# Will this change to a Trainium2 kernel pass its check?

The kernel runs 4 model parts in a row (lintf, samvit, mingru, tinystar) on the 8 cores of one Trainium2 chip. It is written with Tile and Bass and kept as a source tree under src/, which a build step joins into one file. The check builds it, runs it in the instruction-level simulator with the race detector on, and compares the outputs with a reference. The source before the change passes.

## The change

~~~diff
--- a/src/common/consts.py
+++ b/src/common/consts.py
@@ -4,7 +4,7 @@
 FIRST, LAST = "l_attend", "t_sum"
 PLAN = pack("const", 0, (FIRST, LAST), [
     ("ident", (128, 128), BF16),
-    ("flip", (32, 224), BF16),
+    ("flip", (128, 224), BF16),
     ("eps", (128, 2), F32),
     ("ones", (128, 1), BF16),
     ("stat", (128, 2, 6), F32),
--- a/src/common/norm.py
+++ b/src/common/norm.py
@@ -13,6 +13,7 @@
         m = dve.after(ready).bn_stats(stat[:rows, i, :], part)
     m = dve.after(m).bn_aggr(mean[:rows, :], stat[:rows, : len(chunks), :])
     mark = root_of(p, root[:rows, :], mean[:rows, 1:2], 1.0, eps, m)
+    p.steps = (m, mark)
     if negated is None:
         return mark
     return [mark, dve.after(m).tensor_scalar(negated[:rows, :], mean[:rows, 0:1], -1.0, None, ALU.mult)]
--- a/src/lintf/mix.py
+++ b/src/lintf/mix.py
@@ -52,6 +52,8 @@
     residual(p)
     spin(p, 4, 5)
     state = summed(p, states)
+    spin(p, 4, 1)
     mT = ratio(p, q, state)
+    spin(p, 4, 1)
     return chain(p, p.bank[RESIDUAL].ap, rows_by(p.t("l.mT"), p.t("l.wo"), ALL), [mT, p.stream.mark("l.wo")], part="next")
 
--- a/src/lintf/mlp.py
+++ b/src/lintf/mlp.py
@@ -7,10 +7,13 @@
 from src.common.warm import spin
 from src.lintf import config as C
 from src.lintf.mix import ALL, RESIDUAL
-def norm(p, x1):
+def norm(p, x1, gap):
     t, cols, bank = p.t, p.t("l.cols"), p.bank[RESIDUAL]
     root = statistics(p, bank.ap, [ALL], t("stat"), t("mean"), t("root")[:, 0:1], C.EPS, x1)
     p.act.engine.preload_act_table(FN.Gelu_apprx_tanh)
+    gap()
+    spin(p, 4, 2, after=p.steps[0])
+    spin(p, 4, 2, after=p.steps[1])
     xn = centred(p, t("l.xn"), bank.ap, t("mean"), t("root")[:, 0:1], root)
     bank.free = xn
     low, high = turn(p, t("l.xn"), (4, 5), (FOUR[0:2], FOUR[2:4]), xn)
@@ -22,12 +25,12 @@
                        C.column(cols, C.NORM_M, k, C.GAIN), C.column(cols, C.NORM_M, k, C.BIAS), turned)
         p.bank[b].free = m
         marks.append(m)
+    spin(p, 6, 3, after=high)
     return marks
-def stage(p, x1):
+def stage(p, x1, gap):
     t, bank = p.t, p.bank[RESIDUAL]
-    p.stream.unpark("s.vec", "s.rows")
-    spin(p, 4, 6)
-    h2 = norm(p, x1)
+    spin(p, 4, 2)
+    h2 = norm(p, x1, gap)
     hid = up_gelu(p, t("l.hid"), t("l.h2T"), t("l.up"), t("l.cols"), C.BIAS_UP, (0, 1, 2, 3), h2, [p.stream.mark("l.up0", "l.up1", "l.up2", "l.up3")] * 4, plain=True)
     steps = [(t("l.hid")[:, j, :], t("l.down")[:, j, :], hid[j], p.stream.mark(f"l.down{j // 8}")) for j in range(16)]
     m = chain(p, bank.ap, [bias_row(p, t("l.rows"), C.ROW_DOWN, ALL, 128)] + steps, bank.free, part="next")
--- a/src/mingru/windows.py
+++ b/src/mingru/windows.py
@@ -6,7 +6,7 @@
 N = C.OWN
 def prepare(p):
     t, ident = p.t, p.t("ident")
-    p.pool.tensor_tensor(t("m.fold"), ident[:, 0:64], ident[:, 64:128], ALU.add)
+    p.pool.after(p.empty).tensor_tensor(t("m.fold"), ident[:, 0:64], ident[:, 64:128], ALU.add)
     p.pool.tensor_copy(t("m.order")[:, 0 : C.CRIT], ident[:N, C.REST : C.ROWS])
     return p.pool.tensor_copy(t("m.order")[:, C.CRIT : C.ROWS], ident[:N, 0 : C.REST])
 def ahead(p):
--- a/src/samvit/attend.py
+++ b/src/samvit/attend.py
@@ -8,6 +8,9 @@
 from src.samvit import config as C
 EVEN, ODD = 5, 6
 Q_BANKS, K_BANKS = (2, 3, 7), (0, 1, 2)
+def empty(p):
+    m = p.pool.memset(p.t("s.hank")[32:64, :, :], 0.0)
+    p.empty = p.pool.after(m).memset(p.t("s.hank")[64:128, :, :], 0.0)
 def ahead(p):
     parts = [(p.t("s.wide"), JOINED), (p.t("s.wide"), SIX), (p.t("s.tall"), [slice(0, 128)]), (p.t("s.bias"), hidden(12))]
     columns(p, p.t("s.cols"), parts, 1, p.stream.mark("s.vec"), p.act)
@@ -18,15 +21,15 @@
 def position_bias(p, par):
     t, bank = p.t, p.bank[(EVEN, ODD)[par]]
     steps = [(t("flip")[:, c : c + 128], t("s.hank")[:, par::2, c : c + 128]) for c in range(0, 128, 32)]
-    chain(p, bank.ap[:, 0:384], steps, [bank.free, p.stream.mark("s.hank")], part="first")
+    chain(p, bank.ap[:, 0:384], steps, [bank.free, p.empty, p.stream.mark("s.hank")], part="first")
 def norm(p, side, rows):
     t, cols = p.t, p.t("s.cols")
     x = t("l.pair")[:, bass.ds(side, 1), :]
     root = statistics(p, x, [(slice(None), c) for c in C.CHUNKS], t("stat"), t("mean"), t("root")[:, 0:1], C.EPS, rows)
     xn = centred(p, t("s.xn")[:, 0:512].rearrange("p (a f) -> p a f", a=1), x, t("mean"), t("root")[:, 0:1], root)
     p.dve.tensor_copy(t("s.x"), x)
-    position_bias(p, 1)
-    spin(p, 4, 2)
+    spin(p, 4, 2, after=rows)
+    spin(p, 4, 2, after=p.steps[0])
     turned = turn(p, t("s.xn")[:, 0:512], (1, 0), (REPEATED[4:6], REPEATED[0:4]), xn)[::-1]
     marks = []
     for lane, bank, tiles in ((p.dve, 0, range(0, 4)), (p.act, 1, range(4, 6))):
@@ -35,7 +38,7 @@
                        C.column(cols, C.TILES_A, i, C.GAIN_A), C.column(cols, C.TILES_A, i, C.BIAS_A), turned[bank])
         p.bank[bank].free = m
         marks.append(m)
-    position_bias(p, 0)
+    spin(p, 4, 3, after=turned)
     return marks
 def project(p, hT):
     t, cols = p.t, p.t("s.cols")
--- a/src/samvit/loads.py
+++ b/src/samvit/loads.py
@@ -10,11 +10,11 @@
     pick = lambda a: halves[bass.ds(a, 1), :, :, :].rearrange("a p k n -> (a p) k n")
     up, down = tiled(i("w_up")), tiled(i("w_down"))
     small = [
-        Batch("s.vec", wide_loads([i(n) for n in C.WIDE], t("s.wide")) + tall_loads([i(n) for n in C.TALL], t("s.tall")) + wide_loads([i("b_up")], t("s.bias")), "scalar"),
-        Batch("s.rows", wide_loads([i(n) for n in C.ROWS], t("s.rows")), "scalar"),
+        Batch("s.vec", wide_loads([i(n) for n in C.WIDE], t("s.wide")) + tall_loads([i(n) for n in C.TALL], t("s.tall")) + wide_loads([i("b_up")], t("s.bias"))),
+        Batch("s.rows", wide_loads([i(n) for n in C.ROWS], t("s.rows"))),
     ]
     first = [
-        Batch("s.hank", [(t("s.hank"), bass.AP(i("pos_bias").tensor, 384, [[1, 32], [1023, 6], [1, 224]]))]),
+        Batch("s.hank", [(t("s.hank")[0:32, :, :], bass.AP(i("pos_bias").tensor, 384, [[1, 32], [1023, 6], [1, 224]]))]),
         w("wq", "w_q"),
         w("wk", "w_k"),
         w("wv", "w_v"),
--- a/src/samvit/mlp.py
+++ b/src/samvit/mlp.py
@@ -28,6 +28,8 @@
     root, shift, negated = (t("root")[:, i : i + 1] for i in range(3))
     m = statistics(p, row, C.COLS, t("stat"), t("mean"), root, C.EPS, x1, negated)
     xn = centred_halves(p, t("s.xn"), p.pairs[RESIDUAL][:, :, :], t("mean"), root, negated, shift, m)
+    spin(p, 4, 2, after=p.steps[0])
+    spin(p, 4, 2, after=p.steps[1])
     turned = turn(p, t("s.xn"), (6, 0), (SIX[4:6], SIX[0:4]), xn)
     marks = []
     for lane, bank, m0, tiles in ((p.dve, 0, turned[1], range(0, 4)), (p.act, 6, turned[0], range(4, 6))):
@@ -36,6 +38,7 @@
                        C.column(cols, C.TILES_M, k, C.GAIN_M), C.column(cols, C.TILES_M, k, C.BIAS_M), m0)
         p.bank[bank].free = m
         marks.append(m)
+    spin(p, 4, 4, after=turned[1])
     xh = p.act.after(xn).activation(t("s.xh"), row, FN.Copy, scale=0.5)
     p.act.engine.preload_act_table(FN.Gelu_apprx_tanh)
     p.bank[2 * RESIDUAL].free = p.bank[2 * RESIDUAL + 1].free = xh
@@ -44,7 +47,7 @@
     t = p.t
     p.stream.unpark("m.vec", "t.vec")
     x1 = projected(p, heads)
-    spin(p, 4, 6)
+    spin(p, 4, 3)
     h2, xh = norm(p, x1)
     hid = up_gelu(p, t("s.hid"), t("s.h2T"), t("s.up"), t("s.cols"), C.BIAS_UP, (0, 1, 6, 7), h2, [p.stream.mark("s.up0", "s.up1", "s.up2")] * 3)
     roots(p)
--- a/src/samvit/plan.py
+++ b/src/samvit/plan.py
@@ -19,7 +19,7 @@
         ("s.up", (128, 6, 1536), BF16),
         ("s.down", (128, 12, 768), BF16),
     ]),
-    *pack("w4", 18432, (FIRST, A), [("s.hank", (32, 6, 224), BF16)]),
+    *pack("w4", 18432, (FIRST, A), [("s.hank", (128, 6, 224), BF16)]),
     *pack("act", 0, (A, M), [
         ("s.x", (128, 1, 512), BF16),
         ("s.xn", (128, 768), BF16),
--- a/src/samvit/scores.py
+++ b/src/samvit/scores.py
@@ -39,8 +39,9 @@
 def stage(p, qk, v):
     t, out = p.t, p.bank[MIX].ap[:, 0:384].rearrange("p (j r) -> p j r", j=3)
     raw = [scores(p, par, qk) for par in range(2)]
-    spin(p, 4, 6)
+    spin(p, 4, 4)
     raised = [softmax(p, par, raw[par]) for par in range(2)]
+    spin(p, 4, 3, after=raised[0])
     turned = [mixed(p, 0, normalise(p, 0, raised[0]), v)]
     spin(p, 4, 3)
     turned.append(mixed(p, 1, normalise(p, 1, raised[1]), v))
--- a/src/schedule.py
+++ b/src/schedule.py
@@ -50,11 +50,14 @@
             nc.gpsimd.remote_dma_hostgen_rebase()
             k, mine = l_attend.stage(p)
             states = exchange.gather(p, "states", t("l.states"), t("l.mine").rearrange("p j f -> p (j f)"), mine)
+            s_attend.empty(p)
+            p.stream.unpark("s.vec", "s.rows")
             p.stream.through("s.wq", after=states.here)
-            y = l_mlp.stage(p, l_mix.stage(p, k, states))
-            s_attend.ahead(p)
+            y = l_mlp.stage(p, l_mix.stage(p, k, states), gap=lambda: s_attend.ahead(p))
             s_attend.prepare(p)
-            warm.spin(p, 0, 4)
+            s_attend.position_bias(p, 0)
+            s_attend.position_bias(p, 1)
+            warm.spin(p, 0, 1)
             rows = exchange.swap(p, "rows", t("l.pair")[:, 0, :], t("l.pair")[:, 1, :], y)
             p.stream.through("s.up2", after=rows.here)
             qk, v = s_attend.stage(p, side, [y, rows.there])
@@ -94,6 +97,8 @@
             mT = t_attend.stage(p, q, k, v)
             h2 = t_mlp.project(p, mT)
             h2s = exchange.gather(p, "h2s", t("t.h2s"), t("t.h2T").rearrange("p k r -> p (k r)"), h2)
+            for name in ("y1", "y2"):
+                p.foreign.append((h2s.here.sem, h2s.here.count, p.gathered[name]))
             t_mlp.rows(p)
             warm.spin(p, 6, 6)
             part = t_mlp.stage(p, h2s)
~~~

## Review

The diff widens the tiles flip and s.hank to 128 partitions, adds p.empty and moves the unpark of s.vec and s.rows. Which lines of src/ write or read flip, s.hank and m.fold, and which define or call empty, unpark, gathered and foreign?

~~~text
$ grep -rnE '"flip"|s\.hank|m\.fold|m\.order|\.empty|unpark|\.gathered|\.foreign|p\.steps|position_bias' src
src/samvit/mlp.py:45:    p.stream.unpark("m.vec", "t.vec")
src/samvit/plan.py:22:    *pack("w4", 18432, (FIRST, A), [("s.hank", (32, 6, 224), BF16)]),
src/samvit/loads.py:17:        Batch("s.hank", [(t("s.hank"), bass.AP(i("pos_bias").tensor, 384, [[1, 32], [1023, 6], [1, 224]]))]),
src/samvit/attend.py:18:def position_bias(p, par):
src/samvit/attend.py:20:    steps = [(t("flip")[:, c : c + 128], t("s.hank")[:, par::2, c : c + 128]) for c in range(0, 128, 32)]
src/samvit/attend.py:21:    chain(p, bank.ap[:, 0:384], steps, [bank.free, p.stream.mark("s.hank")], part="first")
src/samvit/attend.py:28:    position_bias(p, 1)
src/samvit/attend.py:38:    position_bias(p, 0)
src/schedule.py:43:        p.gathered = slots.gathered(p)
src/schedule.py:67:            exchange.to_first(p, "y0", [(slots.by_rank(p.gathered["y0"]), t("l.pair")[:, 1, :])], None)
src/schedule.py:93:            exchange.to_first(p, "y1y2", [(slots.by_fours(p.gathered["y1"]), t("m.y1")), (slots.by_fours(p.gathered["y2"]), t("m.y2"))], [y1, y2])
src/schedule.py:103:            outputs.copy(p, p.outs[0], p.gathered["y0"], 8)
src/schedule.py:104:            outputs.copy(p, p.outs[1], p.gathered["y1"], 4)
src/schedule.py:106:            outputs.copy(p, p.outs[2][m_config.LENGTH - n :, :], p.gathered["y2"][:n, :], 3)
src/schedule.py:107:            outputs.copy(p, p.outs[2][: m_config.LENGTH - n, :], p.gathered["y2"][n:, :], 7)
src/common/stream.py:28:    def unpark(self, *names):
src/common/consts.py:7:    ("flip", (32, 224), BF16),
src/common/consts.py:15:    pool, ident, flip = p.pool, p.t("ident"), p.t("flip")
src/common/exchange.py:13:    p.foreign += [(arrived, n, dst), (sent, m, src)]
src/common/exchange.py:59:        p.foreign += [(arrived, len(pieces) * TO_FIRST, gathered), (sent, len(pieces) * 16, mine)]
src/common/program.py:34:            self.foreign = []
src/common/program.py:37:            for sem, count, ap in self.foreign:
src/mingru/windows.py:9:    p.pool.tensor_tensor(t("m.fold"), ident[:, 0:64], ident[:, 64:128], ALU.add)
src/mingru/windows.py:10:    p.pool.tensor_copy(t("m.order")[:, 0 : C.CRIT], ident[:N, C.REST : C.ROWS])
src/mingru/windows.py:11:    return p.pool.tensor_copy(t("m.order")[:, C.CRIT : C.ROWS], ident[:N, 0 : C.REST])
src/mingru/windows.py:21:        m = (lane if k == 3 else lane.quiet).matmul(out[:, k, :], t("s.halves")[:, s], t("m.fold")[:, 0 : C.ROWS], start=True, stop=True)
src/mingru/windows.py:27:    t, fold, src, low, high = p.t, p.t("m.fold"), p.t("s.halves"), p.bank[2], p.bank[3]
src/mingru/mlp.py:11:    steps = [(k, *step) for k in range(4) for step in ((t("m.y1")[:, tile(k)], t("m.order")), bias_col(p, t("m.rows"), 0, tile(k), C.ROWS))]
src/mingru/plan.py:10:        ("m.fold", (128, 64), BF16),
src/mingru/plan.py:11:        ("m.order", (64, 40), BF16),
src/lintf/mlp.py:28:    p.stream.unpark("s.vec", "s.rows")
~~~

The grep listed windows.py lines 9 to 11, 21 and 27 in src/mingru, schedule.py as user of p.gathered, and lines 13 and 59 of exchange.py as extending p.foreign. In which order does schedule.py call the stages, including windows.prepare, and what surrounds the moved lines?

~~~text
$ cat -n src/schedule.py | sed -n '36,112p'
36	        p.stream.add(batches)
37	def run(tc, ins, outs):
38	    with ExitStack() as stack, tc.manual_schedule():
39	        p = Program(tc, ins, outs, PLAN, stack)
40	        t, nc = p.t, p.nc
41	        p.stream.add(l_loads.batches(p))
42	        side = nc.vector.snap(nc.vector.partition_id() // 4)
43	        p.gathered = slots.gathered(p)
44	        with p.section("stack"):
45	            p.stream.through("l.rows2")
46	            core = nc.sync.partition_id()
47	            fill(p, core)
48	            norm.roots(p)
49	            consts.make(p)
50	            nc.gpsimd.remote_dma_hostgen_rebase()
51	            k, mine = l_attend.stage(p)
52	            states = exchange.gather(p, "states", t("l.states"), t("l.mine").rearrange("p j f -> p (j f)"), mine)
53	            p.stream.through("s.wq", after=states.here)
54	            y = l_mlp.stage(p, l_mix.stage(p, k, states))
55	            s_attend.ahead(p)
56	            s_attend.prepare(p)
57	            warm.spin(p, 0, 4)
58	            rows = exchange.swap(p, "rows", t("l.pair")[:, 0, :], t("l.pair")[:, 1, :], y)
59	            p.stream.through("s.up2", after=rows.here)
60	            qk, v = s_attend.stage(p, side, [y, rows.there])
61	            folds = m_windows.prepare(p)
62	            mT = s_scores.stage(p, qk, v)
63	            heads = exchange.swap(p, "heads", t("s.other"), t("s.mT").rearrange("p j r -> p (j r)"), mT)
64	            p.stream.through("m.wo1", after=heads.here)
65	            s_mlp.early(p, mT)
66	            part = s_mlp.stage(p, heads)
67	            exchange.to_first(p, "y0", [(slots.by_rank(p.gathered["y0"]), t("l.pair")[:, 1, :])], None)
68	            halves = exchange.scatter(p, "halves", t("s.halves"), t("s.part"), part, "R (m S j) c -> S (R m j) c", m=4, j=4)
69	            p.stream.through("m.gate1", after=halves.here)
70	            ready = m_windows.ahead(p)
71	            doubled = t_keys.double(p)
72	            t_keys.turn(p, range(0, 5), (6, 7, 4, 5), doubled)
73	            piece = m_windows.stage(p, folds, ready, halves.there)
74	            p.act.engine.preload_act_table(FN.Silu)
75	            pieces = exchange.gather(p, "pieces", t("m.pieces"), t("m.piece").rearrange("p k r -> p (k r)"), piece)
76	            p.stream.through("m.up1", after=pieces.here)
77	            y1 = m_windows.rows(p)
78	            t_query.ahead(p)
79	            p.dve.after(p.stream.mark("t.vec")).tensor_scalar(t("t.eighth"), t("t.rows")[0:2, :], 0.125, None, ALU.mult)
80	            t_keys.turn(p, range(5, 8), (4, 5, 6, 7), doubled)
81	            warm.spin(p, 1, 4)
82	            g = m_scan.stage(p, pieces, ready)
83	            norm.roots(p)
84	            trail = exchange.scatter(p, "trail", t("m.gT"), t("m.g"), g)
85	            p.stream.through("t.vn", after=trail.here)
86	            m_mlp.early(p, y1)
87	            t_keys.turn(p, range(8, 12), (3, 4, 5, 6), doubled)
88	            warm.spin(p, 1, 3)
89	            y2 = m_mlp.stage(p, trail)
90	            t_query.prepare(p, pieces.here)
91	            q, k, v = t_query.stage(p, y2)
92	            y2 = m_mlp.output(p)
93	            exchange.to_first(p, "y1y2", [(slots.by_fours(p.gathered["y1"]), t("m.y1")), (slots.by_fours(p.gathered["y2"]), t("m.y2"))], [y1, y2])
94	            mT = t_attend.stage(p, q, k, v)
95	            h2 = t_mlp.project(p, mT)
96	            h2s = exchange.gather(p, "h2s", t("t.h2s"), t("t.h2T").rearrange("p k r -> p (k r)"), h2)
97	            t_mlp.rows(p)
98	            warm.spin(p, 6, 6)
99	            part = t_mlp.stage(p, h2s)
100	            shares = exchange.scatter(p, "shares", t("t.shares"), t("t.part"), part, "R p (S c) -> S p R c")
101	            exchange.gather(p, "all", t("t.all"), t("t.y"), t_total.stage(p, shares))
102	        with tc.If(core == 0):
103	            outputs.copy(p, p.outs[0], p.gathered["y0"], 8)
104	            outputs.copy(p, p.outs[1], p.gathered["y1"], 4)
105	            n = 8 * m_config.CRIT
106	            outputs.copy(p, p.outs[2][m_config.LENGTH - n :, :], p.gathered["y2"][:n, :], 3)
107	            outputs.copy(p, p.outs[2][: m_config.LENGTH - n, :], p.gathered["y2"][n:, :], 7)
108	        nc.scalar.dma_start(out=p.outs[3], in_=t("t.all").rearrange("p s c -> p (s c)"))
~~~

schedule.py line 61 calls m_windows.prepare after s_attend.stage, and lines 52 to 60 show the stages around the moved calls. Line 37 of program.py loops over foreign. When does that loop run, what does it do with semaphore, count and AP, and how are tiles and lanes set up there?

~~~text
$ cat -n src/common/program.py | sed -n '1,70p'
1	from contextlib import contextmanager
2	from src.common.arena import Arena
3	from src.common.lanes import EPOCH, Lane
4	from src.common.stream import Stream
5	class Bank:
6	    def __init__(self, ap):
7	        self.ap, self.free = ap, None
8	class Program:
9	    def __init__(self, tc, ins, outs, plan, stack):
10	        self.tc, self.nc = tc, tc.nc
11	        nc = tc.nc
12	        self.ins = {k: v[tuple(slice(None) for _ in v.shape)] for k, v in ins.items()}
13	        self.outs = [v[:, :] for v in outs]
14	        engines = dict(pe=nc.tensor, act=nc.scalar, dve=nc.vector, pool=nc.gpsimd)
15	        self.lanes = {k: Lane(k, e, tc.alloc_semaphore("lane_" + k)) for k, e in engines.items()}
16	        self.pe, self.act, self.dve, self.pool = (self.lanes[k] for k in engines)
17	        self.arena = Arena(tc, plan, stack)
18	        self.pairs = self.arena.pairs
19	        self.bank = [Bank(self.pairs[i // 2][:, i % 2, :]) for i in range(8)]
20	        self.stream = Stream(self)
21	        self.entered = False
22	    def t(self, name):
23	        return self.arena.ap(name)
24	    @contextmanager
25	    def section(self, name):
26	        done = {}
27	        EPOCH[0] += 1
28	        with self.tc.tile_critical(name=name, done=done):
29	            for lane in self.lanes.values():
30	                lane.begin()
31	            for bank in self.bank:
32	                bank.free = None
33	            self.stream.begin()
34	            self.foreign = []
35	            yield
36	            self.stream.finish(done)
37	            for sem, count, ap in self.foreign:
38	                done.setdefault((sem, count), []).append(whole(ap))
39	            for lane in self.lanes.values():
40	                assert lane.covered, f"{name}: the last instructions of {lane.name} raise nothing"
41	                if lane.count:
42	                    done.setdefault((lane.sem, lane.count), []).extend(whole(a) for a in lane.touched.values())
43	def whole(ap):
44	    t = ap.tensor
45	    return t[tuple(slice(None) for _ in t.shape)]
~~~

schedule.py lines 53 and 59 call p.stream.through next to the exchanges of lines 52 and 58, and the first grep placed unpark at line 28 of stream.py. What does unpark do with parked batches, on which queue and with what wait, and what does a Batch without the scalar argument do?

~~~text
$ cat -n src/common/stream.py | sed -n '1,70p'
1	from src.common.isa import F32
2	from src.common.lanes import Mark
3	RING = 32
4	IN_FLIGHT = 4_000_000
5	LARGE = 60_000
6	class Batch:
7	    def __init__(self, name, loads, queue="sync"):
8	        self.name, self.loads, self.queue = name, loads, queue
9	class Stream:
10	    def __init__(self, program):
11	        self.nc = program.nc
12	        self.ring = [program.tc.alloc_semaphore(f"load{i}") for i in range(RING)]
13	        self.order, self.issued, self.parked = [], 0, {}
14	        self.begin()
15	    def begin(self):
16	        self.count, self.live, self.done, self.flying = [0] * RING, {}, [], []
17	    def add(self, batches):
18	        self.order += batches
19	    def through(self, name, after=None):
20	        self.hold(after)
21	        while True:
22	            batch = self.order.pop(0)
23	            self.issue(batch)
24	            if batch.name == name:
25	                return
26	    def park(self, batches):
27	        self.parked |= {b.name: b for b in batches}
28	    def unpark(self, *names):
29	        for name in names:
30	            self.issue(self.parked.pop(name))
31	    def hold(self, mark):
32	        if mark is not None:
33	            self.nc.sync.wait_ge(mark.sem, mark.count)
34	    def issue(self, batch):
35	        large = size_of(batch.loads[0][0]) >= LARGE
36	        groups = [[load] for load in batch.loads] if large else [batch.loads]
37	        self.live[batch.name] = [self.load(group, getattr(self.nc, batch.queue)) for group in groups]
38	    def load(self, loads, engine):
39	        slot = self.issued % RING
40	        self.issued += 1
41	        if self.count[slot]:
42	            engine.wait_ge(self.ring[slot], self.count[slot])
43	        self.count[slot] += 16 * len(loads)
44	        mark = Mark(self.ring[slot], self.count[slot])
45	        if engine is self.nc.sync:
46	            self.make_room(sum(size_of(dst) for dst, _ in loads), mark)
47	        for dst, src in loads:
48	            engine.dma_start(out=dst, in_=src).then_inc(self.ring[slot], 16)
49	        self.done += [(mark, dst) for dst, _ in loads]
50	        return mark
51	    def make_room(self, size, mark):
52	        while self.flying and sum(n for n, _ in self.flying) + size > IN_FLIGHT:
53	            _, oldest = self.flying.pop(0)
54	            self.nc.sync.wait_ge(oldest.sem, oldest.count)
55	        self.flying.append((size, mark))
56	    def mark(self, *names):
57	        return [self.live.get(n) for n in names]
58	    def finish(self, done):
59	        for mark, ap in self.done:
60	            t = ap.tensor
61	            done.setdefault((mark.sem, mark.count), []).append(t[tuple(slice(None) for _ in t.shape)])
62	def size_of(ap):
63	    n = 4 if ap.dtype == F32 else 2
64	    for k in ap.shape:
65	        n *= k
66	    return n
~~~

Lines 13 and 59 of exchange.py extend p.foreign, and the diff appends h2s.here.sem and h2s.here.count with p.gathered of y1 and y2. Which semaphore and count does gather return as here, who increments it, and which count stands in the to_first entry?

~~~text
$ cat -n src/common/exchange.py | sed -n '1,75p'
1	from concourse.libnrt import CoreAddress, get_dma_mask_from_physical, logical_to_physical_core_id
2	from concourse.replica_groups import get_cc_xor_peer_info
3	from src.common.isa import GROUP
4	from src.common.lanes import Mark
5	CORES_PER_NODE = 128
6	TO_FIRST = 4 * 16 + 4 * 8
7	class Sent:
8	    def __init__(self, here, there):
9	        self.here, self.there = here, there
10	def _semaphores(p, name):
11	    return [p.tc.alloc_semaphore(f"{name}_{end}", fresh=True) for end in ("in", "out")]
12	def _track(p, arrived, n, dst, sent, m, src):
13	    p.foreign += [(arrived, n, dst), (sent, m, src)]
14	    return Sent(Mark(sent, m), Mark(arrived, n))
15	def flat(marks):
16	    if isinstance(marks, (list, tuple)):
17	        return [m for part in marks for m in flat(part)]
18	    return [] if marks is None else [marks]
19	def _broadcast(p, name, dst, src, ready, **how):
20	    arrived, sent = _semaphores(p, name)
21	    pool, last = p.nc.gpsimd, flat(ready)
22	    p.pool.after(last[:-1])
23	    if not p.entered:
24	        how["bir_kernel_barrier"], p.entered = GROUP, True
25	    trigger = pool.remote_dma_broadcast_einops(dst, src, remote_sem=arrived, local_sem=sent, **how)
26	    if last:
27	        trigger.wait_op(last[-1].sem, last[-1].count, "sem-ge")
28	    return _track(p, arrived, trigger.ins.remote_sem_inc(), dst, sent, pool.remote_dma_broadcast_local_sem_inc, src)
29	def gather(p, name, every, mine, ready):
30	    return _broadcast(p, name, every, mine, ready, repeat="R p f -> S p R f")
31	def scatter(p, name, out, mine, ready, pattern="R p S f -> S p R f", **sizes):
32	    return _broadcast(p, name, out, mine, ready, rearrange=pattern, sizes=sizes or None)
33	def swap(p, name, theirs, mine, ready):
34	    arrived, sent = _semaphores(p, name)
35	    pool = p.nc.gpsimd
36	    for arm in pool.switch_core_id(n=CORES_PER_NODE):
37	        peer = get_cc_xor_peer_info(arm.logical, 4)
38	        pool.wait_ge(ready.sem, ready.count)
39	        pool.remote_dma(theirs, mine, remote_sem=arrived, local_sem=sent, pid=peer.peer_pid, routing_id=peer.peer_routing_id, dma_engine_mask=peer.peer_dma_mask)
40	    n = bin(peer.peer_dma_mask).count("1")
41	    return _track(p, arrived, n, theirs, sent, n, mine)
42	def to_first(p, name, pieces, ready):
43	    arrived, sent = _semaphores(p, name)
44	    pool = p.nc.gpsimd
45	    for arm in pool.switch_core_id(n=CORES_PER_NODE):
46	        rank = arm.logical % 8
47	        here, there = (logical_to_physical_core_id(k) for k in (arm.logical, arm.logical - rank))
48	        first, mask = CoreAddress.from_physical(there), get_dma_mask_from_physical(here, there)
49	        for m in flat(ready):
50	            pool.wait_ge(m.sem, m.count)
51	        for gathered, mine in pieces:
52	            pool.remote_dma(gathered[rank], mine, remote_sem=arrived, local_sem=sent, pid=first.pnc, routing_id=first.rid, dma_engine_mask=mask)
53	        own = len(pieces) * bin(mask).count("1")
54	        if rank:
55	            pool.nop().then_inc(arrived, len(pieces) * TO_FIRST)
56	        if own < len(pieces) * 16:
57	            pool.nop().then_inc(sent, len(pieces) * 16 - own)
58	    for gathered, mine in pieces:
59	        p.foreign += [(arrived, len(pieces) * TO_FIRST, gathered), (sent, len(pieces) * 16, mine)]
~~~

Marks are local counts: h2s.here is the sent semaphore, and foreign only fills done. unpark issues at once, before the hold inside through, so s.vec and s.rows, moved from the scalar queue to sync, issue ahead of that hold. Hazards: (a) s.vec or s.rows overwriting live lintf bytes, (b) s.hank and m.fold sharing bytes, (c) done conflict for y1 and y2, (d) banks. Which packs exist, at which offsets and over which stages?

~~~text
$ grep -rnE 'pack\(|^[A-Z, ]+ = "|from src.*plan|"m\.vec"' src
src/tinystar/plan.py:3:FIRST, A, M, S = "l_attend", "t_attend", "t_mlp", "t_sum"
src/tinystar/plan.py:5:    *pack("const", 4608, ("s_attend", S), [
src/tinystar/plan.py:11:    *pack("const", 15616, (FIRST, S), [
src/tinystar/plan.py:18:    *pack("w4", 0, (FIRST, A), [
src/tinystar/plan.py:22:    *pack("w4", 18432, ("s_mlp", A), [("t.kT", (128, 12, 3, 128), BF16)]),
src/tinystar/plan.py:23:    *pack("w1", 36864, ("s_attend", A), [
src/tinystar/plan.py:28:    *pack("w2", 20480, ("m_scan", S), [
src/tinystar/plan.py:33:    *pack("act", 2048, (A, S), [
src/tinystar/plan.py:48:    *pack("act", 4096, (A, S), [
src/tinystar/plan.py:54:    *pack("w2", 0, (A, S), [
src/tinystar/plan.py:58:    *pack("w2", 9216, (M, S), [
src/samvit/mlp.py:45:    p.stream.unpark("m.vec", "t.vec")
src/samvit/plan.py:3:FIRST, A, M = "l_attend", "s_attend", "s_mlp"
src/samvit/plan.py:5:    *pack("const", 7360, (FIRST, M), [
src/samvit/plan.py:13:    *pack("w2", 0, (FIRST, M), [
src/samvit/plan.py:22:    *pack("w4", 18432, (FIRST, A), [("s.hank", (32, 6, 224), BF16)]),
src/samvit/plan.py:23:    *pack("act", 0, (A, M), [
src/samvit/plan.py:28:    *pack("act", 4096, (A, M), [
src/samvit/plan.py:38:    *pack("act", 11392, (A, M), [
src/schedule.py:9:from src.lintf import plan as l_plan
src/schedule.py:13:from src.mingru import plan as m_plan
src/schedule.py:19:from src.samvit import plan as s_plan
src/schedule.py:25:from src.tinystar import plan as t_plan
src/common/slots.py:3:PLAN = pack("recv", 0, ("l_attend", "t_sum"), [
src/common/arena.py:18:def pack(region, start, span, items):
src/common/consts.py:4:FIRST, LAST = "l_attend", "t_sum"
src/common/consts.py:5:PLAN = pack("const", 0, (FIRST, LAST), [
src/mingru/windows.py:14:    m = columns(p, cols[:, 0 : C.SHIFTED], [(t("m.tall"), [slice(0, 128)]), (t("m.wide"), FOUR)], 2, p.stream.mark("m.vec"), p.act)
src/mingru/plan.py:3:FIRST, A, G, M, T = "l_attend", "m_scan", "m_gates", "m_mlp", "t_attend"
src/mingru/plan.py:5:    *pack("const", 1024, ("s_attend", M), [
src/mingru/plan.py:13:    *pack("w3", 0, (FIRST, M), [
src/mingru/plan.py:19:    *pack("w1", 0, ("s_attend", M), [
src/mingru/plan.py:24:    *pack("act", 0, (A, T), [("m.y1", (64, 768), BF16)]),
src/mingru/plan.py:25:    *pack("act", 2048, (A, M), [
src/mingru/plan.py:32:    *pack("act", 5120, (A, M), [
src/mingru/plan.py:40:    *pack("act", 12288, (A, T), [
src/mingru/loads.py:9:    return [Batch("m.vec", vec, "scalar")], own, plain("gate", "w_mgate", 2), plain("up", "w_mup", 2), plain("down", "w_mdown", 4)
src/lintf/plan.py:3:A, M = "l_attend", "l_mlp"
src/lintf/plan.py:5:    *pack("const", 1024, (A, M), [
src/lintf/plan.py:11:    *pack("recv", 16640, (A, M), [("l.wide_m", (2, 512), BF16)]),
(42 lines in all)
~~~

The first grep placed s.hank at line 22 of src/samvit/plan.py in pack w4 at 18432 over FIRST to A. Which bytes hold s.wide, s.tall, s.bias, s.rows, s.hank and the weights in that plan, and over which stages?

~~~text
$ cat -n src/samvit/plan.py | sed -n '1,60p'
1	from src.common.arena import pack
2	from src.common.isa import BF16, F32
3	FIRST, A, M = "l_attend", "s_attend", "s_mlp"
4	PLAN = [
5	    *pack("const", 7360, (FIRST, M), [
6	        ("s.wide", (4, 768), BF16),
7	        ("s.tall", (6, 128), BF16),
8	        ("s.cols", (128, 78), F32),
9	        ("s.bias", (1, 1536), BF16),
10	        ("s.rows", (3, 768), BF16),
11	        ("s.half", (3, 768), BF16),
12	    ]),
13	    *pack("w2", 0, (FIRST, M), [
14	        ("s.wq", (128, 6, 384), BF16),
15	        ("s.wk", (128, 6, 384), BF16),
16	        ("s.wv", (128, 6, 384), BF16),
17	        ("s.own", (128, 3, 768), BF16),
18	        ("s.far", (128, 3, 768), BF16),
19	        ("s.up", (128, 6, 1536), BF16),
20	        ("s.down", (128, 12, 768), BF16),
21	    ]),
22	    *pack("w4", 18432, (FIRST, A), [("s.hank", (32, 6, 224), BF16)]),
23	    *pack("act", 0, (A, M), [
24	        ("s.x", (128, 1, 512), BF16),
25	        ("s.xn", (128, 768), BF16),
26	        ("s.mT", (128, 3, 128), BF16),
27	    ]),
28	    *pack("act", 4096, (A, M), [
29	        ("s.hT", (128, 6, 128), BF16),
30	        ("s.qT", (128, 3, 128), BF16),
31	        ("s.kT", (128, 3, 128), BF16),
32	        ("s.v", (128, 6, 64), BF16),
33	        ("s.top", (128, 2, 3), F32),
34	        ("s.sum", (128, 2, 3), F32),
35	        ("s.pr", (128, 2, 3, 128), BF16),
36	        ("s.prT", (128, 2, 3, 128), BF16),
37	    ]),
38	    *pack("act", 11392, (A, M), [
39	        ("s.xh", (128, 768), F32),
40	        ("s.h2T", (128, 6, 128), BF16),
41	        ("s.hid", (128, 12, 128), BF16),
42	        ("s.part", (128, 768), BF16),
43	    ]),
44	]
~~~

Line 10 of src/mingru/plan.py places m.fold with shape (128, 64), and the patch adds a wait on p.empty before its write. At which bytes and over which stages do m.fold and m.order lie, relative to s.hank?

~~~text
$ cat -n src/mingru/plan.py | sed -n '1,50p'
1	from src.common.arena import pack
2	from src.common.isa import BF16, F32
3	FIRST, A, G, M, T = "l_attend", "m_scan", "m_gates", "m_mlp", "t_attend"
4	PLAN = [
5	    *pack("const", 1024, ("s_attend", M), [
6	        ("m.tall", (6, 128), BF16),
7	        ("m.wide", (1, 512), BF16),
8	        ("m.rows", (1, 512), BF16),
9	        ("m.cols", (128, 15), F32),
10	        ("m.fold", (128, 64), BF16),
11	        ("m.order", (64, 40), BF16),
12	    ]),
13	    *pack("w3", 0, (FIRST, M), [
14	        ("m.wy", (128, 4, 128), BF16),
15	        ("m.wu", (128, 4, 128), BF16),
16	        ("m.wf", (128, 4, 128), BF16),
17	        ("m.wo", (128, 8, 512), BF16),
18	    ]),
19	    *pack("w1", 0, ("s_attend", M), [
20	        ("m.gate", (128, 4, 1536), BF16),
21	        ("m.up", (128, 4, 1536), BF16),
22	        ("m.down", (128, 12, 512), BF16),
23	    ]),
24	    *pack("act", 0, (A, T), [("m.y1", (64, 768), BF16)]),
25	    *pack("act", 2048, (A, M), [
26	        ("m.xq", (128, 4, 40), BF16),
27	        ("m.sq", (128, 4, 40), BF16),
28	        ("m.xg", (128, 4, 40), F32),
29	        ("m.root", (128, 40), F32),
30	        ("m.piece", (128, 4, 40), BF16),
31	    ]),
32	    *pack("act", 5120, (A, M), [
33	        ("m.th", (128, 320), F32),
34	        ("m.keep", (128, 320), F32),
35	        ("m.feed", (128, 320), F32),
36	        ("m.trail", (128, 320), F32),
37	        ("m.side", (128, 320), F32),
38	        ("m.g", (128, 8, 40), BF16),
39	    ]),
40	    *pack("act", 12288, (A, T), [
41	        ("m.h2T", (128, 4, 40), BF16),
42	        ("m.sg", (128, 12, 40), F32),
43	        ("m.hid", (128, 12, 40), BF16),
44	        ("m.yT", (128, 4, 40), BF16),
45	        ("m.y2", (40, 512), BF16),
46	    ]),
47	]
~~~

m.fold starts in const after 1024 while s.hank lies in w4 from 18432, so the printed plans give different regions, and m.fold could overlie lintf's const pack from 1024. Lanes decide the new wait. How do after, quiet, marks and counts in src/common/lanes.py work, and can a lane wait on its own mark?

~~~text
$ cat -n src/common/lanes.py | sed -n '1,80p'
1	EPOCH = [0]
2	class Mark:
3	    def __init__(self, sem, count):
4	        self.sem, self.count, self.epoch = sem, count, EPOCH[0]
5	class Quiet:
6	    def __init__(self, lane):
7	        self.lane = lane
8	    def __getattr__(self, op):
9	        return lambda *args, **how: self.lane.issue(op, False, args, how)
10	class Lane:
11	    def __init__(self, name, engine, sem):
12	        self.name, self.engine, self.sem = name, engine, sem
13	        self.quiet = Quiet(self)
14	        self.begin()
15	    def begin(self):
16	        self.count, self.covered, self.seen, self.touched = 0, True, {}, {}
17	    def after(self, *marks):
18	        for m in marks:
19	            if isinstance(m, (list, tuple)):
20	                self.after(*m)
21	            elif m is not None and m.epoch == EPOCH[0] and self.seen.get(id(m.sem), 0) < m.count:
22	                self.engine.wait_ge(m.sem, m.count)
23	                self.seen[id(m.sem)] = m.count
24	        return self
25	    def issue(self, op, marked, args, how):
26	        for a in (*args, *how.values()):
27	            tensor = getattr(a, "tensor", None)
28	            if tensor is not None and tensor.name not in self.touched:
29	                self.touched[tensor.name] = a
30	        inst = getattr(self.engine, op)(*args, **how)
31	        self.covered = marked
32	        if not marked:
33	            return None
34	        inst.then_inc(self.sem, 1)
35	        self.count += 1
36	        return Mark(self.sem, self.count)
37	    def __getattr__(self, op):
38	        return lambda *args, **how: self.issue(op, True, args, how)
~~~

Line 5 of src/lintf/plan.py opens a const pack at 1024 over l_attend to l_mlp, and the list of packs was cut at 40 of 42 lines. Which other lintf packs exist, do any reach w4 above 18432 or const above 7360, and what lies under m.fold?

~~~text
$ cat -n src/lintf/plan.py | sed -n '1,60p'
1	from src.common.arena import pack
2	from src.common.isa import BF16, F32
3	A, M = "l_attend", "l_mlp"
4	PLAN = [
5	    *pack("const", 1024, (A, M), [
6	        ("l.wide_a", (2, 512), BF16),
7	        ("l.tall", (16, 128), BF16),
8	        ("l.cols", (128, 32), F32),
9	        ("l.rows", (5, 512), BF16),
10	    ]),
11	    *pack("recv", 16640, (A, M), [("l.wide_m", (2, 512), BF16)]),
12	    *pack("w1", 0, (A, M), [
13	        ("l.wk", (128, 4, 512), BF16),
14	        ("l.wv", (128, 4, 512), BF16),
15	        ("l.wq", (128, 4, 512), BF16),
16	        ("l.wo", (128, 4, 512), BF16),
17	        ("l.up", (128, 4, 2048), BF16),
18	        ("l.down", (128, 16, 512), BF16),
19	    ]),
20	    *pack("act", 0, (A, M), [
21	        ("l.x", (128, 512), BF16),
22	        ("l.xn", (128, 512), BF16),
23	        ("l.hT", (128, 4, 128), BF16),
24	        ("l.low", (128, 512), F32),
25	        ("l.exp", (128, 512), F32),
26	        ("l.k", (128, 512), BF16),
27	        ("l.v", (128, 8, 65), BF16),
28	        ("l.mine", (128, 4, 65), BF16),
29	        ("l.state", (128, 4, 65), BF16),
30	        ("l.qT", (128, 4, 128), BF16),
31	        ("l.den", (128, 2, 4, 1), F32),
32	        ("l.mix", (128, 8, 64), BF16),
33	        ("l.mT", (128, 4, 128), BF16),
34	        ("l.h2T", (128, 4, 128), BF16),
35	        ("l.hid", (128, 16, 128), BF16),
36	    ]),
37	]
~~~

A lane's after waits on a mark of the current section that it has not yet waited for, also on one of its own, and lane_pool is raised in pool order; lintf uses no w4, and l.rows ends at 3456 in const. The diff passes after= to spin, relies on flip being written on 128 rows and lets spins write banks 4 and 6. How do spin, consts.make, columns and slots.gathered treat signature, rows, bank.free and lanes?

~~~text
$ grep -rnE 'spin|flip|matmul|transpose\(|\.free|def (gathered|columns|chain|turn|make|ap)\b|"y1"|after=|memset|affine|iota' src/common
src/common/mm.py:1:def chain(p, out, steps, ready=None, part=None):
src/common/mm.py:5:        m = (lane if last else lane.quiet).matmul(out, a, b, start=part != "next" and i == 0, stop=last, skip_group_check=part is not None)
src/common/slots.py:14:OUTPUTS = {"y0": (1024, 512), "y1": (512, 768), "y2": (320, 512)}
src/common/slots.py:15:def gathered(p):
src/common/turn.py:4:def turn(p, src, banks, tiles, ready):
src/common/turn.py:11:            lane = p.pe.after(ready, p.bank[b].free)
src/common/turn.py:12:            m = (lane if last else lane.quiet).transpose(dst[:, n * rows : (n + 1) * rows], src[:, s], ident)
src/common/warm.py:1:def spin(p, bank, count, after=None):
src/common/warm.py:6:        lane = p.pe.after(after, p.bank[bank].free)
src/common/warm.py:7:        m = (lane if i == count - 1 else lane.quiet).matmul(out, ident, wide, start=True, stop=True)
src/common/arena.py:44:    def ap(self, name):
src/common/stream.py:19:    def through(self, name, after=None):
src/common/consts.py:7:    ("flip", (32, 224), BF16),
src/common/consts.py:14:def make(p):
src/common/consts.py:15:    pool, ident, flip = p.pool, p.t("ident"), p.t("flip")
src/common/consts.py:16:    a = pool.memset(ident, 0.0)
src/common/consts.py:17:    p.ident_ready = pool.after(a).affine_select(ident, ident, [[-1, 128]], ALU.not_equal, 1.0, base=0, channel_multiplier=1)
src/common/consts.py:19:        p.eps_ready = pool.memset(p.t("eps")[:, i : i + 1], value)
src/common/consts.py:20:    pool.memset(p.t("ones"), 1.0)
src/common/consts.py:21:    a = pool.memset(flip, 0.0)
src/common/consts.py:22:    pool.after(a).affine_select(flip, flip, [[1, 224]], ALU.not_equal, 1.0, base=-127, channel_multiplier=1)
src/common/vectors.py:26:def columns(p, cols, parts, bank, ready, lane):
src/common/vectors.py:32:        lane_ = p.pe.after(ready, p.ident_ready, p.bank[bank].free)
src/common/vectors.py:33:        m = (lane_ if i == len(todo) - 1 else lane_.quiet).transpose(dst[:, at : at + rows], stack[:, s], p.t("ident")[:rows, :rows])
src/common/vectors.py:37:    p.bank[bank].free = out
src/common/gelu.py:14:                lane = p.pe.after(ready, landed[g // per_bank], bank.free)
src/common/gelu.py:16:                m = (lane if last else lane.quiet).matmul(bank.ap[:, (j - g) * rows : (j - g + 1) * rows], w[:, k, units[j]], xT[:, k, :], start=k == 0, stop=k == deep - 1)
src/common/gelu.py:19:        bank.free = marks[-1]
src/common/thin.py:13:            lane = p.pe.after(ready, marks, None if onto else bank.free)
src/common/thin.py:14:            m = (lane if last else lane.quiet).matmul(
src/common/thin.py:21:        m = (lane if i == len(steps) - 1 else lane.quiet).matmul(out[:, k, :], a, b, start=i == 0, stop=True, skip_group_check=True)
src/common/thin.py:25:    return chain(p, bank.ap[:, 0 : parts[0].shape[-1]], [(ones, x) for x in parts], [ready, bank.free])
src/common/thin.py:37:    m = bank.free = root_of(p, root, bank.ap[:, 0:rows], 1.0 / (128 * tiles), eps, m)
src/common/thin.py:45:    bank.free = c
src/common/thin.py:51:    m = bank.free = root_of(p, root, bank.ap[:, 0:rows], 1.0 / n, eps, m)
src/common/thin.py:57:        lane = p.pe.after(ready, bank.free)
src/common/thin.py:58:        m = (lane if k == tiles - 1 else lane.quiet).transpose(dst[:, tile(k)], src[:, k, :], p.t("ident"))
src/common/program.py:7:        self.ap, self.free = ap, None
src/common/program.py:32:                bank.free = None
src/common/elu.py:8:    bank.free = out_mark
~~~

The diff puts spin(p, 4, 1) before and after ratio in src/lintf/mix.py, and mlp.py takes RESIDUAL from that file. Which bank is RESIDUAL, and do residual, summed or ratio write or read banks 4 or 6 with a lane still reading when the new spins run?

~~~text
$ cat -n src/lintf/mix.py | sed -n '1,58p'
1	from src.common.elu import elu1
2	from src.common.isa import ALU
3	from src.common.mm import bias_col, bias_row, chain, cols_by, rows_by
4	from src.common.turn import bf16, turn
5	from src.common.vectors import FOUR, columns
6	from src.common.warm import spin
7	from src.lintf import config as C
8	ALL = slice(0, 512)
9	RESIDUAL = 7
10	def queries(p, k):
11	    t, bank = p.t, p.bank[5]
12	    for j in range(4):
13	        s = slice(j * 128, j * 128 + 128)
14	        steps = cols_by(t("l.hT"), t("l.wq"), s) + [bias_col(p, t("l.rows"), C.ROW_Q, s, 128)]
15	        m = chain(p, bank.ap[:, s], steps, p.stream.mark("l.wq"))
16	    return elu1(p, t("l.qT").rearrange("p j r -> p (j r)"), bank, t("l.low"), t("l.exp"), m, k)
17	def residual(p):
18	    t = p.t
19	    parts = [(t("l.wide_m"), FOUR), (t("l.tall"), [slice(0, 128)])]
20	    columns(p, t("l.cols")[:, 8:32], parts, 0, p.stream.mark("l.vec"), p.act)
21	    bias = bias_row(p, t("l.rows"), C.ROW_O, ALL, 128)
22	    return chain(p, p.bank[RESIDUAL].ap, [(t("ident"), t("l.x")), bias], [p.bank[RESIDUAL].free, p.stream.mark("l.rows2")], part="first")
23	def summed(p, states):
24	    t, bank = p.t, p.bank[6]
25	    out = bank.ap[:, 0:260]
26	    m = chain(p, out, [(t("ident"), t("l.states")[:, s, :]) for s in range(8)], [states.there, bank.free])
27	    bank.free = p.act.after(m).copy(t("l.state").rearrange("p j f -> p (j f)"), out)
28	    return bank.free
29	def ratio(p, q, state):
30	    t, pair = p.t, p.pairs[0]
31	    for par in range(2):
32	        lo, out = par * 64, pair[:, par, 0:260].rearrange("p (j f) -> p j f", j=4)
33	        for j in range(4):
34	            lane = p.pe.after(q, state, p.bank[par].free)
35	            m = (lane if j == 3 else lane.quiet).matmul(out[:, j, :], t("l.qT")[lo : lo + 64, j, :], t("l.state")[lo : lo + 64, j, :], start=True, stop=True)
36	    spin(p, 4, 3)
37	    both = pair[:, :, 0:260].rearrange("p a (j f) -> p a j f", j=4)
38	    den = t("l.den")
39	    d = p.dve.after(m).tensor_scalar(den, both[:, :, :, 64:65], C.FLOOR, None, ALU.add)
40	    d = p.dve.after(d).reciprocal(den, den)
41	    mixed = t("l.mix").rearrange("p (j a) f -> p a j f", a=2)
42	    d = p.dve.after(d).tensor_tensor(mixed, both[:, :, :, 0:64], den.to_broadcast([128, 2, 4, 64]), ALU.mult)
43	    p.bank[0].free = p.bank[1].free = d
44	    low, high = turn(p, t("l.mix").rearrange("p h f -> p (h f)"), (2, 3), (FOUR[0:2], FOUR[2:4]), d)
45	    src = lambda b: bf16(p.bank[b])[:, 0:256].rearrange("p (k r) -> p k r", k=2)
46	    a = p.dve.after(low).tensor_copy(t("l.mT")[:, 0:2, :], src(2))
47	    b = p.act.after(high).copy(t("l.mT")[:, 2:4, :], src(3))
48	    p.bank[2].free, p.bank[3].free = a, b
49	    return [a, b]
50	def stage(p, k, states):
51	    q = queries(p, k)
52	    residual(p)
53	    spin(p, 4, 5)
54	    state = summed(p, states)
55	    mT = ratio(p, q, state)
56	    return chain(p, p.bank[RESIDUAL].ap, rows_by(p.t("l.mT"), p.t("l.wo"), ALL), [mT, p.stream.mark("l.wo")], part="next")
~~~

spin takes after and waits for bank.free, consts.make fills all of flip, columns waits for ready and free, RESIDUAL is 7 and ratio uses banks 0 to 3, and bank 4 for its spin. The body of slots.gathered was not shown. m.fold starts inside l.rows, which ends at 1024+1024+256+128+1024 = 3456; pool passes swap's wait on y first. Does the check confirm that the changed kernel passes?

## Verdict

1. The change zeroes s.hank rows 32 to 127, contracts over 128 rows, moves position_bias, ahead and the unpark earlier, and adds spins.
2. Contraction: consts.py 21-22 write the whole of flip. The rows of s.hank above 31 are zeroed, and the chain now waits for p.empty and the load, so the extra products are zero.
3. s.hank bytes: the packs list gives w4 18432 also to t.kT, from s_mlp on. Widening adds no bytes per partition.
4. s.vec and s.rows now issue on sync before the hold of stream.py 33. They lie in const from 7360, live from l_attend; lintf's const pack ends at 3456, so no live lintf tile is overwritten. The ring and room waits concern earlier loads, so no cycle appears.
5. Banks: spin, turn and columns wait for bank.free. Bank 6 is freed by summed (mix.py 27), bank 1 by ratio (line 43), and RESIDUAL is 7. No bank shown loses its wait.
6. m.fold overlies the end of l.rows. Before and now, pool waits for y in swap before windows.prepare; the added wait on p.empty is for an earlier pool instruction, so it cannot block.
7. The weightiest risk is foreign: h2s.here is a local sent mark. program.py 37-38 append, so the arrival entries stay. How Tile merges entries, and the type slots.gathered returns, were not read; these stay open, likely harmless.
8. Also open: the return of softmax and the bank of v, likely fine.

Forecast: passes.

## The check

~~~text
tile_stack_lintf_samvit_mingru_tinystar.py: 46 modules, 1647 lines
Relative error of output 0 in the simulator: 2.729e-03
Relative error of output 1 in the simulator: 4.136e-03
Relative error of output 2 in the simulator: 5.122e-03
Relative error of output 3 in the simulator: 6.115e-03
1 passed
~~~

## What the pass rests on

The check answered yes: 1 passed, with errors from 2.729e-03 to 6.115e-03. The wait on p.empty in position_bias could carry the order between pool's memset of s.hank and PE's matmuls. What does src/samvit/attend.py wait for in the chain, and does any other line there order PE after pool's memset?

~~~text
$ cat -n src/samvit/attend.py | sed -n '1,60p'
1	from concourse import bass
2	from src.common.isa import ALU, FN
3	from src.common.mm import bias_row, chain, cols_by, rows_by
4	from src.common.norm import centred, roots, statistics
5	from src.common.turn import bf16, scaled, turn
6	from src.common.vectors import JOINED, REPEATED, SIX, columns, hidden
7	from src.common.warm import spin
8	from src.samvit import config as C
9	EVEN, ODD = 5, 6
10	Q_BANKS, K_BANKS = (2, 3, 7), (0, 1, 2)
11	def empty(p):
12	    m = p.pool.memset(p.t("s.hank")[32:64, :, :], 0.0)
13	    p.empty = p.pool.after(m).memset(p.t("s.hank")[64:128, :, :], 0.0)
14	def ahead(p):
15	    parts = [(p.t("s.wide"), JOINED), (p.t("s.wide"), SIX), (p.t("s.tall"), [slice(0, 128)]), (p.t("s.bias"), hidden(12))]
16	    columns(p, p.t("s.cols"), parts, 1, p.stream.mark("s.vec"), p.act)
17	def prepare(p):
18	    t = p.t
19	    roots(p)
20	    p.dve.after(p.stream.mark("s.rows")).tensor_scalar(t("s.half")[:2, :], t("s.rows")[:2, :], 0.5, None, ALU.mult)
21	def position_bias(p, par):
22	    t, bank = p.t, p.bank[(EVEN, ODD)[par]]
23	    steps = [(t("flip")[:, c : c + 128], t("s.hank")[:, par::2, c : c + 128]) for c in range(0, 128, 32)]
24	    chain(p, bank.ap[:, 0:384], steps, [bank.free, p.empty, p.stream.mark("s.hank")], part="first")
25	def norm(p, side, rows):
26	    t, cols = p.t, p.t("s.cols")
27	    x = t("l.pair")[:, bass.ds(side, 1), :]
28	    root = statistics(p, x, [(slice(None), c) for c in C.CHUNKS], t("stat"), t("mean"), t("root")[:, 0:1], C.EPS, rows)
29	    xn = centred(p, t("s.xn")[:, 0:512].rearrange("p (a f) -> p a f", a=1), x, t("mean"), t("root")[:, 0:1], root)
30	    p.dve.tensor_copy(t("s.x"), x)
31	    spin(p, 4, 2, after=rows)
32	    spin(p, 4, 2, after=p.steps[0])
33	    turned = turn(p, t("s.xn")[:, 0:512], (1, 0), (REPEATED[4:6], REPEATED[0:4]), xn)[::-1]
34	    marks = []
35	    for lane, bank, tiles in ((p.dve, 0, range(0, 4)), (p.act, 1, range(4, 6))):
36	        for n, i in enumerate(tiles):
37	            m = scaled(p, lane, t("s.hT")[:, i, :], bf16(p.bank[bank])[:, n * 128 : n * 128 + 128],
38	                       C.column(cols, C.TILES_A, i, C.GAIN_A), C.column(cols, C.TILES_A, i, C.BIAS_A), turned[bank])
39	        p.bank[bank].free = m
40	        marks.append(m)
41	    spin(p, 4, 3, after=turned)
42	    return marks
43	def project(p, hT):
44	    t, cols = p.t, p.t("s.cols")
45	    vb = p.bank[4]
46	    for j in range(3):
47	        s = slice(j * 128, j * 128 + 128)
48	        qb, kb = p.bank[Q_BANKS[j]], p.bank[K_BANKS[j]]
49	        q = chain(p, qb.ap[:, 0:128], cols_by(t("s.hT"), t("s.wq"), s), [hT, p.stream.mark("s.wq"), qb.free])
50	        q = p.dve.after(q).tensor_scalar(t("s.qT")[:, j, :], qb.ap[:, 0:128], cols[:, C.BIAS_Q + j : C.BIAS_Q + j + 1], C.SCALE, ALU.add, ALU.mult)
51	        k = chain(p, kb.ap[:, 0:128], cols_by(t("s.hT"), t("s.wk"), s), [p.stream.mark("s.wk"), kb.free])
52	        k = p.act.after(k).activation(t("s.kT")[:, j, :], kb.ap[:, 0:128], FN.Identity, bias=cols[:, C.BIAS_K + j : C.BIAS_K + j + 1])
53	        qb.free, kb.free = q, k
54	    v = chain(p, vb.ap[:, 0:384], rows_by(t("s.hT"), t("s.wv"), slice(0, 384)) + [bias_row(p, t("s.rows"), C.ROW_V, slice(0, 384), 128)], [p.stream.mark("s.wv", "s.rows"), vb.free])
55	    v = p.dve.after(v).tensor_copy(t("s.v"), vb.ap[:, 0:384].rearrange("p (h f) -> p h f", h=6))
56	    vb.free = v
57	    return [q, k], v
58	def stage(p, side, rows):
59	    return project(p, norm(p, side, rows))
~~~

The lines of attend.py show the exact wait of position_bias. A failure without it would depend on how the race detector judges a write and a read on two engines. Which files and lines in lib/concourse mention RaceCondition or a race detector, and do they state the rule?

~~~text
$ grep -rnE 'RaceCondition|SemaphoreRace|race.detect|data race' lib/concourse
(library or docs, not printed)
~~~

It would also depend on whether PE already learns of pool's memset through another wait before position_bias. Which lines of src/ issue work on the pool lane or nc.gpsimd, or wait for a pool mark such as eps_ready or ident_ready?

~~~text
$ grep -rnE '\bpool\b|gpsimd|ident_ready|eps_ready|\.empty' src
src/tinystar/query.py:9:    t, pool = p.t, p.pool
src/tinystar/query.py:12:    p.bias_q = pool.after(m).tensor_scalar(bias, bias, C.SCALE, None, ALU.mult)
src/tinystar/query.py:13:    pool.tensor_copy(t("t.swap")[:, 0:64], t("ident")[:, 64:128])
src/tinystar/query.py:14:    pool.tensor_copy(t("t.swap")[:, 64:128], t("ident")[:, 0:64])
src/tinystar/query.py:15:    p.voids = pool.memset(t("t.void"), C.VOID)
src/tinystar/query.py:16:    pool.after(p.stream.mark("t.pick")).tensor_copy(t("t.sel"), t("t.pick"))
src/tinystar/query.py:18:    pool, t = p.pool.after(free), p.t
src/tinystar/query.py:20:    p.zeros = pool.memset(t("t.qq"), 0.0)
src/samvit/attend.py:12:    m = p.pool.memset(p.t("s.hank")[32:64, :, :], 0.0)
src/samvit/attend.py:13:    p.empty = p.pool.after(m).memset(p.t("s.hank")[64:128, :, :], 0.0)
src/samvit/attend.py:24:    chain(p, bank.ap[:, 0:384], steps, [bank.free, p.empty, p.stream.mark("s.hank")], part="first")
src/schedule.py:50:            nc.gpsimd.remote_dma_hostgen_rebase()
src/schedule.py:53:            s_attend.empty(p)
src/common/norm.py:7:    m = p.act.after(ready, p.eps_ready).activation(root, total, FN.Ln, bias=p.t("eps")[: root.shape[0], column : column + 1], scale=scale)
src/common/consts.py:15:    pool, ident, flip = p.pool, p.t("ident"), p.t("flip")
src/common/consts.py:16:    a = pool.memset(ident, 0.0)
src/common/consts.py:17:    p.ident_ready = pool.after(a).affine_select(ident, ident, [[-1, 128]], ALU.not_equal, 1.0, base=0, channel_multiplier=1)
src/common/consts.py:19:        p.eps_ready = pool.memset(p.t("eps")[:, i : i + 1], value)
src/common/consts.py:20:    pool.memset(p.t("ones"), 1.0)
src/common/consts.py:21:    a = pool.memset(flip, 0.0)
src/common/consts.py:22:    pool.after(a).affine_select(flip, flip, [[1, 224]], ALU.not_equal, 1.0, base=-127, channel_multiplier=1)
src/common/vectors.py:32:        lane_ = p.pe.after(ready, p.ident_ready, p.bank[bank].free)
src/common/exchange.py:21:    pool, last = p.nc.gpsimd, flat(ready)
src/common/exchange.py:22:    p.pool.after(last[:-1])
src/common/exchange.py:25:    trigger = pool.remote_dma_broadcast_einops(dst, src, remote_sem=arrived, local_sem=sent, **how)
src/common/exchange.py:28:    return _track(p, arrived, trigger.ins.remote_sem_inc(), dst, sent, pool.remote_dma_broadcast_local_sem_inc, src)
src/common/exchange.py:35:    pool = p.nc.gpsimd
src/common/exchange.py:36:    for arm in pool.switch_core_id(n=CORES_PER_NODE):
src/common/exchange.py:38:        pool.wait_ge(ready.sem, ready.count)
src/common/exchange.py:39:        pool.remote_dma(theirs, mine, remote_sem=arrived, local_sem=sent, pid=peer.peer_pid, routing_id=peer.peer_routing_id, dma_engine_mask=peer.peer_dma_mask)
src/common/exchange.py:44:    pool = p.nc.gpsimd
src/common/exchange.py:45:    for arm in pool.switch_core_id(n=CORES_PER_NODE):
src/common/exchange.py:50:            pool.wait_ge(m.sem, m.count)
src/common/exchange.py:52:            pool.remote_dma(gathered[rank], mine, remote_sem=arrived, local_sem=sent, pid=first.pnc, routing_id=first.rid, dma_engine_mask=mask)
src/common/exchange.py:55:            pool.nop().then_inc(arrived, len(pieces) * TO_FIRST)
src/common/exchange.py:57:            pool.nop().then_inc(sent, len(pieces) * 16 - own)
src/common/program.py:14:        engines = dict(pe=nc.tensor, act=nc.scalar, dve=nc.vector, pool=nc.gpsimd)
src/common/program.py:16:        self.pe, self.act, self.dve, self.pool = (self.lanes[k] for k in engines)
src/mingru/windows.py:9:    p.pool.after(p.empty).tensor_tensor(t("m.fold"), ident[:, 0:64], ident[:, 64:128], ALU.add)
src/mingru/windows.py:10:    p.pool.tensor_copy(t("m.order")[:, 0 : C.CRIT], ident[:N, C.REST : C.ROWS])
(45 lines in all)
~~~

The library grep placed the race names in race_detector.pyi at lines 41 to 54; the src grep listed 40 of 45 lines, with no PE wait on a pool mark after empty but p.empty in position_bias. What rule do the first 80 lines of that file give for two engines touching the same bytes?

~~~text
$ cat -n lib/concourse/race_detector.pyi | sed -n '1,80p'
(library or docs, not printed)
~~~

The first 80 lines of race_detector.pyi gave per-engine clocks and the race classes, but not the full rule for two engines touching the same bytes. Attend.py line 24 is the wait for pool's memsets, and the hank load waits for states.here, whose trigger precedes them. Does the kernel fail once that wait is taken out?

The wait on p.empty in position_bias (src/samvit/attend.py line 24) orders the two pool memsets of s.hank rows 32 to 127 before the PE matmuls that now contract over 128 rows. The mark of s.hank covers the load of rows 0 to 31; that load is held for states.here, and pool issues the memsets after triggering that gather. No PE wait on a later pool mark was seen before the chain. Without p.empty nothing read orders the memsets with the matmuls, so the race detector should name them.

~~~diff
--- a/src/samvit/attend.py
+++ b/src/samvit/attend.py
@@ -21,7 +21,7 @@
 def position_bias(p, par):
     t, bank = p.t, p.bank[(EVEN, ODD)[par]]
     steps = [(t("flip")[:, c : c + 128], t("s.hank")[:, par::2, c : c + 128]) for c in range(0, 128, 32)]
-    chain(p, bank.ap[:, 0:384], steps, [bank.free, p.empty, p.stream.mark("s.hank")], part="first")
+    chain(p, bank.ap[:, 0:384], steps, [bank.free, p.stream.mark("s.hank")], part="first")
 def norm(p, side, rows):
     t, cols = p.t, p.t("s.cols")
     x = t("l.pair")[:, bass.ds(side, 1), :]
~~~

The build should succeed and the run should end with a RaceCondition between a pool memset of s.hank and a PE matmul of position_bias that reads s.hank, likely because the memsets finish early enough that no uninitialized read appears.

~~~text
tile_stack_lintf_samvit_mingru_tinystar.py: 46 modules, 1647 lines
E   concourse.bass_interp.WorkerRaceCondition: Worker process crashed during simulation: 1 (exit code 1), 2 (exit code 1), 3 (exit code 1), 4 (exit code 1), 5 (exit code 1), 6 (exit code 1), 7 (exit code 1), 8 (exit code 1)
E   Worker 1 raised bass_rust.RaceCondition: Single-core race (core 0)
E   READ(timed_kernel/s.hank_132) without proper synchronization with prior op WRITE(timed_kernel/s.hank_132) which is Pool instruction #14, but this READ is only synchronized with Pool instructions through #13.
E   Prior Instruction I-276 :  PL Memset out=[dt.bfloat16@timed_kernel/s.hank_132_set+43008:[[1344, 32], [1, 1344]]] mode=Const constant=0  update:S[lane_pool]++1 layer=timed_kernel
E   Current Instruction I-613 :  PE Matmult wait:S[load19]>=16 out=[dt.float32@pair2_set+512:[[1024, 128], [1, 384]]] in=[dt.bfloat16@timed_kernel/s.hank_132_set:[[1344, 128], [448, 3], [1, 128]], dt.bfloat16@timed_kernel/flip_164_set:[[224, 128], [1, 128]]] start_tensor_calc=True stop_tensor_calc=False tile_size=(128, 128) tile_position=(0, 0)  layer=timed_kernel
E   Prior WRITE AP: PhysicalAccessPattern(ap=[[1344, 32], [1, 1344]], offset=43008, dtype=dt.bfloat16, dynamic_ap_info=None, memref='timed_kernel/s.hank_132', memsetref='timed_kernel/s.hank_132_set', shape_register=None, bass_ap=None)
E   Current READ AP: PhysicalAccessPattern(ap=[[1344, 128], [448, 3], [1, 128]], offset=0, dtype=dt.bfloat16, dynamic_ap_info=None, memref='timed_kernel/s.hank_132', memsetref='timed_kernel/s.hank_132_set', shape_register=None, bass_ap=None)
E   Shadow view of prior WRITE:161
E   Shadow view of current READ:455
E   Prior Instruction Traceback:
E     File "test_sim_stack_lintf_samvit_mingru_tinystar.py", line 1161, in test_tile_stack_lintf_samvit_mingru_tinystar
E       _rtest()
E     File "test_sim_stack_lintf_samvit_mingru_tinystar.py", line 867, in test_tile_stack_lintf_samvit_mingru_tinystar
E       _ret = tile_stack_lintf_samvit_mingru_tinystar_kernel(tc, ins, outs)
E     File "src/main.py:16, in tile_stack_lintf_samvit_mingru_tinystar_kernel
E       schedule__run(tc, ins, outs)
E     File "src/schedule.py:53, in schedule__run
E       samvit_attend__empty(p)
E     File "src/samvit/attend.py:12, in samvit_attend__empty
E       m = p.pool.memset(p.t("s.hank")[32:64, :, :], 0.0)
E     File "src/common/lanes.py:38, in <lambda>
E       return lambda *args, **how: self.issue(op, True, args, how)
E     File "src/common/lanes.py:30, in issue
E       inst = getattr(self.engine, op)(*args, **how)
E   Current Instruction Traceback:
E     File "test_sim_stack_lintf_samvit_mingru_tinystar.py", line 1161, in test_tile_stack_lintf_samvit_mingru_tinystar
E       _rtest()
E     File "test_sim_stack_lintf_samvit_mingru_tinystar.py", line 867, in test_tile_stack_lintf_samvit_mingru_tinystar
E       _ret = tile_stack_lintf_samvit_mingru_tinystar_kernel(tc, ins, outs)
E     File "src/main.py:16, in tile_stack_lintf_samvit_mingru_tinystar_kernel
E       schedule__run(tc, ins, outs)
E     File "src/schedule.py:58, in schedule__run
E       samvit_attend__position_bias(p, 0)
E     File "src/samvit/attend.py:24, in samvit_attend__position_bias
E       common_mm__chain(p, bank.ap[:, 0:384], steps, [bank.free, p.stream.mark("s.hank")], part="first")
E     File "src/common/mm.py:5, in common_mm__chain
E       m = (lane if last else lane.quiet).matmul(out, a, b, start=part != "next" and i == 0, stop=last, skip_group_check=part is not None)
E     File "src/common/lanes.py:9, in <lambda>
E       return lambda *args, **how: self.lane.issue(op, False, args, how)
E     File "src/common/lanes.py:30, in issue
E       inst = getattr(self.engine, op)(*args, **how)
E   caused by RuntimeError: in instruction I-613: OpDebugInfo(OpDebugInfoData { op_name: None, tensorizer_id: None, filename: Some("tile_stack_lintf_samvit_mingru_tinystar.py"), lineno: Some(94), bass_funcname: Some("common_lanes__Lane.issue"), kernel_name: Some("test_tile_stack_lintf_samvit_mingru_tinystar:timed_kernel"), 
E   (The other workers' errors are in this exception's `raised`, and on stderr.)
1 failed
~~~

## Why

The changed position_bias in src/samvit/attend.py contracts over 128 rows of s.hank, written by two sources: the load fills rows 0 to 31, and two pool memsets in empty fill rows 32 to 127. The chain waits for the load's mark and for p.empty, the lane_pool mark of the second memset, which waits for the first. With p.empty removed from line 24, worker 1 raised RaceCondition: a PE matmul, waiting for load19 >= 16, read s.hank while synchronized with Pool only through instruction #13; the memset from line 12 was #14. The runs do not isolate the wait before m.fold, the earlier unpark, the added foreign entries or the spins.

In these versions, position_bias held where its waits covered each writer of the s.hank rows it read, and failed where the memsets were left uncovered.

Read before the verdict: src/schedule.py:36-112, src/common/program.py:1-70, src/common/stream.py:1-70, src/common/exchange.py:1-75, src/samvit/plan.py:1-60, src/mingru/plan.py:1-50, src/common/lanes.py:1-80, src/lintf/plan.py:1-60, src/lintf/mix.py:1-58.
